# Will this change to a Trainium2 kernel pass its check?

The kernel runs 3 model parts in a row (whispe, codegen350, persimmon) on the 8 cores of one Trainium2 chip. It is written with Tile and Bass and kept as a source tree under src/, which a build step joins into one file. The check builds it, runs it in the instruction-level simulator with the race detector on, and compares the outputs with a reference. The source before the change passes.

## The change

~~~diff
--- a/src/codegen350/down.py
+++ b/src/codegen350/down.py
@@ -7,5 +7,5 @@
     pairs = [(k["c.mix"], k["c.wo"])] + [(k["c.hid"][:, m, :], k["c.wdn"][:, m, :]) for m in range(4)]
     for n, j in enumerate(tiles):
         down_tile(k, "c_down", banks[n], pairs, j, part[:, j, :])
-        send_partial(k, k["e.got1"][:, 1024 * j : 1024 * (j + 1)], part[:, j, :])
+        send_partial(k, k["e.got"][:, 1024 * j : 1024 * (j + 1)], part[:, j, :])
 
--- a/src/codegen350/hand_over.py
+++ b/src/codegen350/hand_over.py
@@ -5,7 +5,7 @@
     row(k, "c.bdn", k.ins["codegen350_b_down"])
 def total(k, rows, tiles, bank):
     k.live[f"c.total{rows.start}"] = ps = k.banks.f32("c_sum", bank, 2)
-    reduce_rows(k, ps[rows], [(j, partial(k, "e.got1", 1024 * j, 1024)) for j in tiles], rows, "c.bdn", (k["w.y"],))
+    reduce_rows(k, ps[rows], [(j, partial(k, "e.got", 1024 * j, 1024)) for j in tiles], rows, "c.bdn", (k["w.y"],))
 def store(k, rows):
     k.nc.scalar.copy(out=k["c.y"][rows, :], in_=k[f"c.total{rows.start}"][rows].rearrange("p a b -> p (a b)"))
 def to_rank0(k, rows, tiles):
--- a/src/codegen350/plan.py
+++ b/src/codegen350/plan.py
@@ -17,8 +17,8 @@
     Buffer("c.sin", (128, 512), BF16, "start", "c.qkv"),
 ]
 WORK = [
-    Buffer("c.angle", (128, 2, 4, 16), BF16, "start", "w.attend"),
-    Buffer("c.wide", (128, 2, 4, 128), BF16, "start", "w.attend"),
+    Buffer("c.angle", (128, 2, 4, 16), BF16, "w.attend", "w.out"),
+    Buffer("c.wide", (128, 2, 4, 128), BF16, "w.attend", "w.out"),
     Buffer("c.z", (64, 1024), BF16, "c.norm", "c.norm"),
     Buffer("c.hl", (128, 8, 64), BF16, "c.norm", "c.attend"),
     Buffer("c.raw", (128, 3, 512), BF16, "c.qkv", "c.qkv"),
--- a/src/common/kit.py
+++ b/src/common/kit.py
@@ -15,6 +15,10 @@
     def take(self, name):
         self.live[name] = self.arena.take(name)
         return self.live[name]
+    def take_rows(self, name, used):
+        tile = self.take(name)
+        self.nc.gpsimd.memset(tile[used:, :], 0.0)
+        return tile
     def __getitem__(self, name):
         return self.live[name]
     def local_rows(self, tile, source, tiles):
--- a/src/common/landing.py
+++ b/src/common/landing.py
@@ -4,8 +4,7 @@
     Buffer("e.mix", (128, 768), BF16, "start", "end"),
     Buffer("e.h0", (128, 4096), BF16, "start", "end"),
     Buffer("e.h1", (128, 2048), BF16, "start", "end"),
-    Buffer("e.got0", (128, 6144), BF16, "start", "end"),
-    Buffer("e.got1", (128, 4096), BF16, "start", "end"),
+    Buffer("e.got", (128, 6144), BF16, "start", "end"),
 ]
 BOXES = {"e.rows0": (8, 96, 1024), "e.rows1": (8, 64, 1024), "e.rows2": (8, 32, 2048)}
 SENDS = 28
--- a/src/common/stream.py
+++ b/src/common/stream.py
@@ -1,4 +1,5 @@
 from dataclasses import dataclass
+RING = 12
 @dataclass(frozen=True)
 class Load:
     buffer: str
@@ -6,13 +7,16 @@
     source: object
 class Stream:
     def __init__(self, kit):
-        self.kit = kit
+        self.kit, self.count = kit, 0
+        self.sems = [kit.tc.alloc_semaphore(f"stream{i}") for i in range(RING)]
     def run(self, loads):
         k = self.kit
         for one in loads:
-            if one.buffer not in k.live:
-                k.take(one.buffer)
-            k.nc.sync.dma_start(out=one.view(k[one.buffer]), in_=one.source(k.ins))
+            tile = k.live.get(one.buffer) or k.take(one.buffer)
+            sem = self.sems[self.count % RING]
+            self.count += 1
+            with k.tc.tile_critical(name=f"load_{one.buffer}", done={(sem, 16): [tile]}):
+                k.nc.sync.dma_start(out=one.view(tile), in_=one.source(k.ins)).then_inc(sem, 16)
 def blocked(name):
     return lambda ins: ins[name].rearrange("(p k) n -> p k n", k=8)
 def tall(name):
--- a/src/persimmon/config.py
+++ b/src/persimmon/config.py
@@ -3,5 +3,6 @@
 FIRST = 2
 WIDTH = 2048
 HIDDEN = 1024
+FIRST_COLUMN = 2048
 ROWS = slice(32, 64)
 
--- a/src/persimmon/down.py
+++ b/src/persimmon/down.py
@@ -1,6 +1,6 @@
 from src.common.ffn import down_tile
 from src.common.finish import send_partial
-from src.persimmon.config import TILES
+from src.persimmon.config import FIRST_COLUMN, TILES
 def run(k):
     part = k.take("p.part")
     for j in range(TILES):
@@ -9,5 +9,5 @@
             pairs = [(k["p.hid"][:, m, :], k[f"p.wdn{m // 2}"][:, m % 2, cols]) for m in range(8)]
             down_tile(k, "p_down", 4 + 2 * half if j == 0 else 2 * half, pairs, j, part[:, j, cols])
             at = 2048 * j + 1024 * half
-            send_partial(k, k["e.got0"][:, at : at + 1024], part[:, j, cols])
+            send_partial(k, k["e.got"][:, FIRST_COLUMN + at : FIRST_COLUMN + at + 1024], part[:, j, cols])
 
--- a/src/persimmon/finish.py
+++ b/src/persimmon/finish.py
@@ -1,14 +1,14 @@
 from src.common.finish import collect, reduce_rows
 from src.common.landing import partial
 from src.common.params import row
-from src.persimmon.config import FIRST, ROWS, TILES
+from src.persimmon.config import FIRST, FIRST_COLUMN, ROWS, TILES
 def load(k):
     row(k, "p.bdn", k.ins["persimmon_b_down"])
 def run(k):
     y, box = k.take("p.y"), k["e.rows2"]
     for half in range(2):
         cols, ps = slice(1024 * half, 1024 * (half + 1)), k.banks.f32("p_sum", 4 + 2 * half, 2)
-        parts = [(FIRST + i, partial(k, "e.got0", 2048 * i + 1024 * half, 1024)) for i in range(TILES)]
+        parts = [(FIRST + i, partial(k, "e.got", FIRST_COLUMN + 2048 * i + 1024 * half, 1024)) for i in range(TILES)]
         reduce_rows(k, ps[ROWS], parts, ROWS, "p.bdn", (k["c.y"],), cols.start)
         for n in range(2):
             at = slice(cols.start + 512 * n, cols.start + 512 * (n + 1))
--- a/src/persimmon/plan.py
+++ b/src/persimmon/plan.py
@@ -4,7 +4,7 @@
 SHARDS = {"persimmon_w_up": (None, AXES), "persimmon_b_up": (AXES,), "persimmon_w_down": (AXES, None)}
 WEIGHTS = [
     *(Buffer(f"p.wup{i}", (128, 4, 1024), BF16, "w.qkv", "p.up") for i in range(4)),
-    *(Buffer(f"p.wdn{i}", (128, 2, 2048), BF16, "w.up", "p.down") for i in range(4)),
+    *(Buffer(f"p.wdn{i}", (128, 2, 2048), BF16, "w.attend", "p.down") for i in range(4)),
 ]
 WORK = [
     Buffer("p.z", (64, 1024), BF16, "p.norm", "p.norm"),
--- a/src/schedule.py
+++ b/src/schedule.py
@@ -25,7 +25,7 @@
 from src.whispe import plan as w_plan
 from src.whispe import qkv as w_qkv
 STAGES = (
-    "start", "w.norm", "w.qkv", "w.attend", "w.out", "w.up", "w.down", "w.hand", "c.norm", "w.late", "c.qkv",
+    "start", "w.norm", "w.qkv", "w.values", "w.attend", "w.out", "w.up", "w.down", "w.hand", "c.norm", "w.late", "c.qkv",
     "c.attend", "c.up", "c.down", "c.hand", "p.norm", "c.late", "p.up", "p.down", "p.finish", "end",
 )
 LEAD, TRAIL = range(4), range(4, 6)
@@ -39,19 +39,21 @@
     w_norm.load(k)
     w_qkv.load(k)
     k.stream.run(w_plan.LOADS + c_plan.LOADS)
-    for name in ("w.xl", "w.hi", "w.lo", "w.y"):
-        k.nc.gpsimd.memset(k.take(name)[w.MINE :, :], 0.0)
-    k.local_rows(k["w.xl"], k.ins["whispe_x"], w.TILES)
+    k.local_rows(k.take_rows("w.xl", w.MINE), k.ins["whispe_x"], w.TILES)
     w_attend.prepare(k)
-    for one in (w_out.load, w_up.load, w_hand.load, c_rotary.load, c_norm.load, c_up.load, c_hand.load):
+    for one in (w_out.load, w_up.load, w_hand.load, c_norm.load, c_up.load, c_hand.load):
         one(k)
     for one in (p_norm.load, p_up.load, p_finish.load):
         one(k)
     k.consts.late()
+def behind_values(k):
+    k.stream.run(p_plan.DOWN_LOADS)
+    c_rotary.load(k)
 def run(k):
     w_norm.run(k, w_qkv.Projections(k).step)
     k.stream.run(p_plan.UP_LOADS)
-    w_attend.run(k)
+    w_attend.run(k, lambda: behind_values(k))
+    w_out.prepare(k)
     w_out.project(k, w.LEAD, 2)
     warm(k, 7, 10)
     w_out.norm(k, w.LEAD)
@@ -62,10 +64,10 @@
     w_out.norm(k, w.TRAIL)
     w_out.send(k, w.TRAIL, 4, "e.h1", "w.hl1")
     w_up.run(k, w.LEAD, "e.h0", 4, 2)
-    k.stream.run(p_plan.DOWN_LOADS)
     w_down.run(k, LEAD, (0, 2, 4, 6), lambda j: j != 0 and w_down.send(k, 0 if j == 1 else j, j + 1))
     w_up.run(k, w.TRAIL, "e.h1", 0, 4, later=True)()
     k.nc.scalar.preload_act_table_set(EXP_SET)
+    k.take_rows("w.y", w.MINE)
     w_hand.total(k, w.LEAD, LEAD, 2)
     c_norm.norm(k)
     w_down.run(k, TRAIL, (4, 6), lambda j: None)
@@ -73,7 +75,7 @@
     w_down.send(k, 4, 6)
     w_hand.store(k, w.LEAD)
     c_attend.prepare(k)
-    k.nc.gpsimd.memset(k.take("c.y")[c.MINE.stop :, :], 0.0)
+    k.take_rows("c.y", c.MINE.stop)
     warm(k, 7, 16)
     c_qkv.project(k, 4)
     store_lead = c_up.run(k, c.LEAD, 0)
--- a/src/whispe/attend.py
+++ b/src/whispe/attend.py
@@ -32,12 +32,13 @@
         for h in range(2):
             a.scores(i, h)
             yield
-def run(k):
+def run(k, behind_values):
     a = k["w.att"]
     k.take("w.mix")
     for n, _ in enumerate(scores(a, 0)):
         if n:
             qkv.values(k, n - 1, 3 + n)
+    behind_values()
     a.max_row(0)
     fills = [(h, pair) for pair in range(3) for h in range(2)]
     for c in range(3):
--- a/src/whispe/ffn_down.py
+++ b/src/whispe/ffn_down.py
@@ -9,5 +9,5 @@
         then(j)
 def send(k, lo, hi):
     part = k["w.part"][:, lo:hi, :].rearrange("p a b -> p (a b)")
-    send_partial(k, k["e.got0"][:, 1024 * lo : 1024 * hi], part)
+    send_partial(k, k["e.got"][:, 1024 * lo : 1024 * hi], part)
 
--- a/src/whispe/hand_over.py
+++ b/src/whispe/hand_over.py
@@ -5,7 +5,7 @@
     row(k, "w.bdn", k.ins["whispe_b_down"])
 def total(k, rows, tiles, bank):
     k.live[f"w.total{rows.start}"] = ps = k.banks.f32("w_sum", bank, 2)
-    parts = [(j, partial(k, "e.got0", 1024 * j, 1024)) for j in tiles]
+    parts = [(j, partial(k, "e.got", 1024 * j, 1024)) for j in tiles]
     reduce_rows(k, ps[rows], parts, rows, "w.bdn", (k["w.hi"], k["w.lo"]))
 def store(k, rows):
     k.nc.scalar.copy(out=k["w.y"][rows, :], in_=k[f"w.total{rows.start}"][rows].rearrange("p a b -> p (a b)"))
--- a/src/whispe/out_proj.py
+++ b/src/whispe/out_proj.py
@@ -3,10 +3,15 @@
 from src.common.params import add_row, columns, row
 from src.common.transpose import BLOCKS, turn_rows
 from src.common.types import ALU
+from src.whispe.config import MINE
 def load(k):
     row(k, "w.bo", k.ins["whispe_b_o"])
     columns(k, "w.gm", k.ins["whispe_g_m"], BLOCKS)
     columns(k, "w.bm", k.ins["whispe_b_m"], BLOCKS)
+def prepare(k):
+    k.take("w.z")
+    for name in ("w.hi", "w.lo"):
+        k.take_rows(name, MINE)
 def project(k, rows, bank):
     nc, wo, mixg = k.nc, k["w.wo"], mixed(k, rows.start, rows.stop)
     k.live[f"w.sum{rows.start}"] = ps = k.banks.f32("w_out", bank, 2)
@@ -17,8 +22,6 @@
         for r in range(8):
             nc.tensor.matmul(out, lhsT=mixg[:, r, :], rhs=wo[:, r, cols], start=False, stop=r == 7)
 def norm(k, rows):
-    if "w.z" not in k.live:
-        k.take("w.z")
     normalize(k, k["w.z"], k[f"w.sum{rows.start}"], rows)
 def send(k, rows, bank, landing, hl):
     own, ps = k.take(hl), k[f"w.sum{rows.start}"][rows].rearrange("p a b -> p (a b)")
--- a/src/whispe/plan.py
+++ b/src/whispe/plan.py
@@ -9,7 +9,7 @@
 WEIGHTS = [
     Buffer("w.wq", (128, 8, 128), BF16, "start", "w.qkv"),
     Buffer("w.wk", (128, 8, 128), BF16, "start", "w.qkv"),
-    Buffer("w.wv", (128, 8, 128), BF16, "start", "w.attend"),
+    Buffer("w.wv", (128, 8, 128), BF16, "start", "w.values"),
     Buffer("w.wo", (128, 8, 1024), BF16, "start", "w.out"),
     Buffer("w.wup", (128, 8, 512), BF16, "start", "w.late"),
     Buffer("w.wdn", (128, 4, 1024), BF16, "start", "w.late"),
@@ -18,20 +18,20 @@
     Buffer("w.x", (128, 6, 1024), BF16, "start", "w.norm"),
     Buffer("w.xl", (128, 1024), BF16, "start", "w.out"),
     Buffer("w.junk", (128, 1024), BF16, "start", "w.norm"),
-    Buffer("w.h", (128, 8, 768), BF16, "w.norm", "w.attend"),
+    Buffer("w.h", (128, 8, 768), BF16, "w.norm", "w.values"),
     Buffer("w.q", (128, 2, 768), BF16, "start", "w.attend"),
     Buffer("w.k", (128, 2, 768), BF16, "start", "w.attend"),
     Buffer("w.v", (128, 2, 6, 128), BF16, "start", "w.attend"),
     Buffer("w.p", (128, 2, 2, 6, 256), BF16, "w.attend", "w.attend"),
     Buffer("w.mix", (128, 768), BF16, "w.attend", "w.out"),
-    Buffer("w.hi", (128, 1024), BF16, "start", "w.late"),
-    Buffer("w.lo", (128, 1024), BF16, "start", "w.late"),
+    Buffer("w.hi", (128, 1024), BF16, "w.out", "w.late"),
+    Buffer("w.lo", (128, 1024), BF16, "w.out", "w.late"),
     Buffer("w.z", (96, 1024), BF16, "w.out", "w.out"),
     Buffer("w.hl0", (128, 8, 64), BF16, "w.out", "w.late"),
     Buffer("w.hl1", (128, 8, 32), BF16, "w.out", "w.late"),
     Buffer("w.hid", (128, 4, 768), BF16, "w.up", "w.late"),
     Buffer("w.part", (128, 6, 1024), BF16, "w.down", "w.late"),
-    Buffer("w.y", (128, 1024), BF16, "start", "c.late"),
+    Buffer("w.y", (128, 1024), BF16, "w.hand", "c.late"),
 ]
 LOADS = [
     Load("w.wk", whole, blocked("whispe_w_k")),
~~~

## Review

The diff merges e.got0 and e.got1 into e.got, changes lifetimes in three plan files, and moves loads and memsets in src/schedule.py. Starting from those schedule hunks: in which order does the run function take, load and use the buffers?

~~~text
$ cat -n src/schedule.py | sed -n '26,105p'
26	from src.whispe import qkv as w_qkv
27	STAGES = (
28	    "start", "w.norm", "w.qkv", "w.attend", "w.out", "w.up", "w.down", "w.hand", "c.norm", "w.late", "c.qkv",
29	    "c.attend", "c.up", "c.down", "c.hand", "p.norm", "c.late", "p.up", "p.down", "p.finish", "end",
30	)
31	LEAD, TRAIL = range(4), range(4, 6)
32	C_LEAD, C_TRAIL = range(2, 4), range(2)
33	def shards():
34	    return {**w_plan.SHARDS, **c_plan.SHARDS, **p_plan.SHARDS}
35	def buffers(tables):
36	    weights = [*w_plan.WEIGHTS, *c_plan.WEIGHTS, *p_plan.WEIGHTS]
37	    return [*tables, *landing.BUFFERS, *weights, *w_plan.WORK, *c_plan.WORK, *p_plan.WORK]
38	def load(k):
39	    w_norm.load(k)
40	    w_qkv.load(k)
41	    k.stream.run(w_plan.LOADS + c_plan.LOADS)
42	    for name in ("w.xl", "w.hi", "w.lo", "w.y"):
43	        k.nc.gpsimd.memset(k.take(name)[w.MINE :, :], 0.0)
44	    k.local_rows(k["w.xl"], k.ins["whispe_x"], w.TILES)
45	    w_attend.prepare(k)
46	    for one in (w_out.load, w_up.load, w_hand.load, c_rotary.load, c_norm.load, c_up.load, c_hand.load):
47	        one(k)
48	    for one in (p_norm.load, p_up.load, p_finish.load):
49	        one(k)
50	    k.consts.late()
51	def run(k):
52	    w_norm.run(k, w_qkv.Projections(k).step)
53	    k.stream.run(p_plan.UP_LOADS)
54	    w_attend.run(k)
55	    w_out.project(k, w.LEAD, 2)
56	    warm(k, 7, 10)
57	    w_out.norm(k, w.LEAD)
58	    w_out.send(k, w.LEAD, 4, "e.h0", "w.hl0")
59	    w_out.project(k, w.TRAIL, 0)
60	    c_rotary.tables(k)
61	    warm(k, 7, 10)
62	    w_out.norm(k, w.TRAIL)
63	    w_out.send(k, w.TRAIL, 4, "e.h1", "w.hl1")
64	    w_up.run(k, w.LEAD, "e.h0", 4, 2)
65	    k.stream.run(p_plan.DOWN_LOADS)
66	    w_down.run(k, LEAD, (0, 2, 4, 6), lambda j: j != 0 and w_down.send(k, 0 if j == 1 else j, j + 1))
67	    w_up.run(k, w.TRAIL, "e.h1", 0, 4, later=True)()
68	    k.nc.scalar.preload_act_table_set(EXP_SET)
69	    w_hand.total(k, w.LEAD, LEAD, 2)
70	    c_norm.norm(k)
71	    w_down.run(k, TRAIL, (4, 6), lambda j: None)
72	    c_norm.send(k, 0)
73	    w_down.send(k, 4, 6)
74	    w_hand.store(k, w.LEAD)
75	    c_attend.prepare(k)
76	    k.nc.gpsimd.memset(k.take("c.y")[c.MINE.stop :, :], 0.0)
77	    warm(k, 7, 16)
78	    c_qkv.project(k, 4)
79	    store_lead = c_up.run(k, c.LEAD, 0)
80	    c_qkv.values(k, 7)
81	    w_hand.total(k, w.TRAIL, TRAIL, 2)
82	    w_hand.store(k, w.TRAIL)
83	    w_hand.to_rank0(k, w.LEAD, LEAD)
84	    w_hand.to_rank0(k, w.TRAIL, TRAIL)
85	    c_attend.maxima(k, 1)
86	    c_attend.run(k, 1)
87	    store_lead()
88	    c_down.run(k, C_LEAD, (4, 6))
89	    k.nc.scalar.preload_act_table_set(EXP_SET)
90	    c_attend.maxima(k, 0)
91	    c_attend.run(k, 0)
92	    c_hand.total(k, c.LEAD, C_LEAD, 0)
93	    p_norm.norm(k)
94	    store_trail = c_up.run(k, c.TRAIL, 2)
95	    p_norm.send(k, 4)
96	    c_hand.store(k, c.LEAD)
97	    store_trail()
98	    c_down.run(k, C_TRAIL, (4, 6))
99	    p_up.prepare(k)
100	    p_up.run(k, (0,))
101	    c_hand.total(k, c.TRAIL, C_TRAIL, 6)
102	    c_hand.store(k, c.TRAIL)
103	    p_up.run(k, (1,))
104	    c_hand.to_rank0(k, c.LEAD, C_LEAD)
105	    c_hand.to_rank0(k, c.TRAIL, C_TRAIL)
~~~

The run function orders w_hand.total for LEAD at line 69 and for TRAIL at line 81, ahead of c_down at lines 88 and 98. The diff puts whispe, codegen350 and persimmon partials into one e.got: how does src/common land partials?

~~~text
$ grep -rnE . src/common/landing.py
1:from src.common.arena import Buffer
2:from src.common.types import BF16
3:BUFFERS = [
4:    Buffer("e.mix", (128, 768), BF16, "start", "end"),
5:    Buffer("e.h0", (128, 4096), BF16, "start", "end"),
6:    Buffer("e.h1", (128, 2048), BF16, "start", "end"),
7:    Buffer("e.got0", (128, 6144), BF16, "start", "end"),
8:    Buffer("e.got1", (128, 4096), BF16, "start", "end"),
9:]
10:BOXES = {"e.rows0": (8, 96, 1024), "e.rows1": (8, 64, 1024), "e.rows2": (8, 32, 2048)}
11:SENDS = 28
12:def allocate(k):
13:    for b in BUFFERS:
14:        k.take(b.name)
15:    for name, shape in BOXES.items():
16:        k.live[name] = k.nc.dram_tensor(name.replace(".", "_"), list(shape), BF16, addr_space="Shared")
17:    return [k[b.name][:] for b in BUFFERS] + [k[name][:, :, :] for name in BOXES]
18:def mixed(k, lo, hi):
19:    return k["e.mix"][:, 8 * lo : 8 * hi].rearrange("p (r c) -> p r c", r=8)
20:def hidden(k, name, rows):
21:    return k[name][:, : 64 * rows].rearrange("p (r b c) -> p r b c", r=8, b=8)
22:def partial(k, name, at, width):
23:    return k[name][:, at : at + width]
~~~

The sums go through reduce_rows and c_down sends through send_partial, both from src/common/finish.py. What does a send call, which tile does a sum read, and does it wait there?

~~~text
$ cat -n src/common/finish.py | sed -n '1,60p'
1	from src.common.params import add_row
2	from src.common.types import SLICE
3	def send_partial(k, got, part):
4	    k.exchange.scatter(got, part, "R (S t) c -> S (R t) c")
5	def reduce_rows(k, ps, parts, rows, bias, residuals, at=0):
6	    nc, sel = k.nc, k.consts.select
7	    for n in range(ps.shape[1]):
8	        wide = slice(512 * n, 512 * (n + 1))
9	        add_row(k, ps[:, n, :], bias, slice(at + wide.start, at + wide.stop), start=True, stop=False)
10	        for one in residuals:
11	            nc.tensor.matmul(ps[:, n, :], lhsT=k.consts.ident[:, rows], rhs=one[:, wide], start=False, stop=False)
12	        for i, (j, got) in enumerate(parts):
13	            nc.tensor.matmul(ps[:, n, :], lhsT=sel[:, j, rows], rhs=got[:, wide], start=False, stop=i == len(parts) - 1)
14	def collect(k, box, rows, at, out, first, tiles):
15	    k.exchange.gather(box[:, at, :], rows, "R p c -> S R p c")
16	    view = out.rearrange("(j r t) c -> j r t c", r=8, t=SLICE)
17	    for i in range(tiles):
18	        lo = at.start + i * SLICE
19	        k.nc.sync.dma_start(out=view[first + i], in_=box[:, lo : lo + SLICE, :])
~~~

src/common/finish.py lines 3 to 14 show send_partial calls k.exchange.scatter and reduce_rows multiplies slices of the landing tile directly, without an explicit wait there. src/common/landing.py line 1 imports Buffer from src/common/arena.py, which places the buffers by the lifetimes that the diff changes. How does the arena choose offsets?

~~~text
$ cat -n src/common/arena.py | sed -n '1,70p'
1	from dataclasses import dataclass
2	from concourse import mybir
3	ALIGN = 64
4	LIMIT = 190 * 1024
5	@dataclass(frozen=True)
6	class Buffer:
7	    name: str
8	    shape: tuple
9	    dtype: object
10	    born: str
11	    dies: str
12	    @property
13	    def size(self):
14	        n = 4 if self.dtype == mybir.dt.float32 else 2
15	        for d in self.shape[1:]:
16	            n *= d
17	        return -(-n // ALIGN) * ALIGN
18	def pack(buffers, stages):
19	    at = {s: i for i, s in enumerate(stages)}
20	    placed, where = [], {}
21	    for b in buffers:
22	        lo, hi = at[b.born], at[b.dies]
23	        assert lo <= hi, f"{b.name} dies before it is born"
24	        busy = sorted((o, o + s) for o, s, l, h in placed if l <= hi and lo <= h)
25	        spot = 0
26	        for start, end in busy:
27	            if start - spot >= b.size:
28	                break
29	            spot = max(spot, end)
30	        assert spot + b.size <= LIMIT, f"{b.name}: no room at {spot} for {b.size} bytes"
31	        assert b.name not in where, f"{b.name} is listed twice"
32	        placed.append((spot, b.size, lo, hi))
33	        where[b.name] = spot
34	    return where
35	class Arena:
36	    def __init__(self, pool, buffers, stages):
37	        self.pool = pool
38	        self.buffers = {b.name: b for b in buffers}
39	        self.where = pack(buffers, stages)
40	    def take(self, name):
41	        b = self.buffers[name]
42	        return self.pool.tile(list(b.shape), b.dtype, offset=self.where[name], name=name.replace(".", "_"))
~~~

src/common/arena.py lines 20 to 33 show first fit in list order: stage spans, sizes and list order decide sharing, and pack keeps no bytes for a use outside its span. src/schedule.py line 81 sums TRAIL after c_qkv.project at line 78, while the diff lists w.hi and w.lo as dead after w.late; other hazards are e.got reuse, ring semaphores and early loads. What spans and sizes does src/whispe/plan.py list?

~~~text
$ cat -n src/whispe/plan.py | sed -n '1,60p'
1	from src.common.arena import Buffer
2	from src.common.stream import Load, blocked, tall, whole
3	from src.common.types import AXES, BF16
4	SHARDS = {
5	    "whispe_w_q": (None, AXES), "whispe_w_k": (None, AXES), "whispe_w_v": (None, AXES),
6	    "whispe_b_q": (AXES,), "whispe_b_k": (AXES,), "whispe_b_v": (AXES,),
7	    "whispe_w_up": (None, AXES), "whispe_b_up": (AXES,), "whispe_w_down": (AXES, None),
8	}
9	WEIGHTS = [
10	    Buffer("w.wq", (128, 8, 128), BF16, "start", "w.qkv"),
11	    Buffer("w.wk", (128, 8, 128), BF16, "start", "w.qkv"),
12	    Buffer("w.wv", (128, 8, 128), BF16, "start", "w.attend"),
13	    Buffer("w.wo", (128, 8, 1024), BF16, "start", "w.out"),
14	    Buffer("w.wup", (128, 8, 512), BF16, "start", "w.late"),
15	    Buffer("w.wdn", (128, 4, 1024), BF16, "start", "w.late"),
16	]
17	WORK = [
18	    Buffer("w.x", (128, 6, 1024), BF16, "start", "w.norm"),
19	    Buffer("w.xl", (128, 1024), BF16, "start", "w.out"),
20	    Buffer("w.junk", (128, 1024), BF16, "start", "w.norm"),
21	    Buffer("w.h", (128, 8, 768), BF16, "w.norm", "w.attend"),
22	    Buffer("w.q", (128, 2, 768), BF16, "start", "w.attend"),
23	    Buffer("w.k", (128, 2, 768), BF16, "start", "w.attend"),
24	    Buffer("w.v", (128, 2, 6, 128), BF16, "start", "w.attend"),
25	    Buffer("w.p", (128, 2, 2, 6, 256), BF16, "w.attend", "w.attend"),
26	    Buffer("w.mix", (128, 768), BF16, "w.attend", "w.out"),
27	    Buffer("w.hi", (128, 1024), BF16, "start", "w.late"),
28	    Buffer("w.lo", (128, 1024), BF16, "start", "w.late"),
29	    Buffer("w.z", (96, 1024), BF16, "w.out", "w.out"),
30	    Buffer("w.hl0", (128, 8, 64), BF16, "w.out", "w.late"),
31	    Buffer("w.hl1", (128, 8, 32), BF16, "w.out", "w.late"),
32	    Buffer("w.hid", (128, 4, 768), BF16, "w.up", "w.late"),
33	    Buffer("w.part", (128, 6, 1024), BF16, "w.down", "w.late"),
34	    Buffer("w.y", (128, 1024), BF16, "start", "c.late"),
35	]
36	LOADS = [
37	    Load("w.wk", whole, blocked("whispe_w_k")),
38	    Load("w.wq", whole, blocked("whispe_w_q")),
39	    Load("w.wv", whole, blocked("whispe_w_v")),
40	    Load("w.wo", whole, tall("whispe_w_o")),
41	    Load("w.wup", whole, blocked("whispe_w_up")),
42	    Load("w.wdn", whole, tall("whispe_w_down")),
43	]
~~~

src/whispe/plan.py lines 27, 28 and 31 end w.hi, w.lo and w.hl1 at w.late, and line 34 ends w.y at c.late; in the diff w.hi and w.lo move from birth at start to w.out. The diff also changes src/codegen350/plan.py. Which codegen350 tiles are born at c.qkv or later, in which order and of which size, so that they could take the bytes of w.hi and w.lo?

~~~text
$ cat -n src/codegen350/plan.py | sed -n '1,60p'
1	from src.common.arena import Buffer
2	from src.common.stream import Load, blocked, tall, whole
3	from src.common.types import AXES, BF16
4	SHARDS = {
5	    "codegen350_w_q": (None, AXES), "codegen350_w_k": (None, AXES), "codegen350_w_v": (None, AXES),
6	    "codegen350_w_o": (AXES, None), "codegen350_w_up": (None, AXES), "codegen350_b_up": (AXES,),
7	    "codegen350_w_down": (AXES, None),
8	}
9	WEIGHTS = [
10	    Buffer("c.wq", (128, 8, 128), BF16, "start", "c.qkv"),
11	    Buffer("c.wk", (128, 8, 128), BF16, "start", "c.qkv"),
12	    Buffer("c.wv", (128, 8, 128), BF16, "start", "c.qkv"),
13	    Buffer("c.wo", (128, 1024), BF16, "start", "c.late"),
14	    Buffer("c.wup", (128, 8, 512), BF16, "start", "c.late"),
15	    Buffer("c.wdn", (128, 4, 1024), BF16, "start", "c.late"),
16	    Buffer("c.cos", (128, 512), BF16, "start", "c.qkv"),
17	    Buffer("c.sin", (128, 512), BF16, "start", "c.qkv"),
18	]
19	WORK = [
20	    Buffer("c.angle", (128, 2, 4, 16), BF16, "start", "w.attend"),
21	    Buffer("c.wide", (128, 2, 4, 128), BF16, "start", "w.attend"),
22	    Buffer("c.z", (64, 1024), BF16, "c.norm", "c.norm"),
23	    Buffer("c.hl", (128, 8, 64), BF16, "c.norm", "c.attend"),
24	    Buffer("c.raw", (128, 3, 512), BF16, "c.qkv", "c.qkv"),
25	    Buffer("c.turn", (128, 4, 512), BF16, "c.qkv", "c.qkv"),
26	    Buffer("c.q", (128, 2, 512), BF16, "w.late", "c.late"),
27	    Buffer("c.k", (128, 2, 512), BF16, "w.late", "c.late"),
28	    Buffer("c.v", (128, 2, 4, 128), BF16, "w.late", "c.late"),
29	    Buffer("c.p", (128, 2, 2, 4, 256), BF16, "c.attend", "c.late"),
30	    Buffer("c.mix", (128, 512), BF16, "c.attend", "c.late"),
31	    Buffer("c.hid", (128, 4, 512), BF16, "c.up", "c.late"),
32	    Buffer("c.part", (128, 4, 1024), BF16, "c.down", "c.late"),
33	    Buffer("c.y", (128, 1024), BF16, "w.late", "p.finish"),
34	]
35	LOADS = [
36	    Load("c.wq", whole, blocked("codegen350_w_q")),
37	    Load("c.wk", whole, blocked("codegen350_w_k")),
38	    Load("c.wv", whole, blocked("codegen350_w_v")),
39	    Load("c.wup", whole, blocked("codegen350_w_up")),
40	    Load("c.wo", whole, lambda ins: ins["codegen350_w_o"][:, :]),
41	    Load("c.wdn", whole, tall("codegen350_w_down")),
42	]
~~~

src/codegen350/plan.py lines 24, 25 and 31 show c.raw and c.turn born at c.qkv and c.hid at c.up, outside the listed span of w.hi and w.lo, though line 81 of src/schedule.py still sums TRAIL after them. buffers(tables) at src/schedule.py line 35 puts tables and persimmon first fit too. Which further Buffer entries and callers of buffers exist?

~~~text
$ grep -rnE 'Buffer\((f?"[^wce]|[^f"])|buffers\(|tables|tile_pool|Arena\(|e\.got|alloc_semaphore' src
src/main.py:14:    Buffer("k.ident", (128, 128), BF16, "start", "end"),
src/main.py:15:    Buffer("k.select", (128, 6, 96), BF16, "start", "end"),
src/main.py:16:    Buffer("k.swap", (128, 128), BF16, "start", "end"),
src/main.py:17:    Buffer("k.mask_q", (128, 128), BF16, "start", "end"),
src/main.py:18:    Buffer("k.mask_k", (128, 128), BF16, "start", "end"),
src/main.py:19:    Buffer("k.ones", (128, 512), BF16, "start", "end"),
src/main.py:20:    Buffer("k.rows", ROWS_SHAPE, BF16, "start", "end"),
src/main.py:26:        k = Kit(tc, tc.nc, ins, outs, Arena(sbuf, schedule.buffers(TABLES), schedule.STAGES), Banks(psum), small)
src/schedule.py:35:def buffers(tables):
src/schedule.py:37:    return [*tables, *landing.BUFFERS, *weights, *w_plan.WORK, *c_plan.WORK, *p_plan.WORK]
src/schedule.py:60:    c_rotary.tables(k)
src/common/landing.py:7:    Buffer("e.got0", (128, 6144), BF16, "start", "end"),
src/common/landing.py:8:    Buffer("e.got1", (128, 4096), BF16, "start", "end"),
src/whispe/ffn_down.py:12:    send_partial(k, k["e.got0"][:, 1024 * lo : 1024 * hi], part)
src/whispe/hand_over.py:8:    parts = [(j, partial(k, "e.got0", 1024 * j, 1024)) for j in tiles]
src/persimmon/down.py:12:            send_partial(k, k["e.got0"][:, at : at + 1024], part[:, j, cols])
src/persimmon/plan.py:6:    *(Buffer(f"p.wup{i}", (128, 4, 1024), BF16, "w.qkv", "p.up") for i in range(4)),
src/persimmon/plan.py:7:    *(Buffer(f"p.wdn{i}", (128, 2, 2048), BF16, "w.up", "p.down") for i in range(4)),
src/persimmon/plan.py:10:    Buffer("p.z", (64, 1024), BF16, "p.norm", "p.norm"),
src/persimmon/plan.py:11:    Buffer("p.zl", (128, 8, 32), BF16, "p.norm", "p.up"),
src/persimmon/plan.py:12:    Buffer("p.h", (128, 16, 256), BF16, "p.up", "p.up"),
src/persimmon/plan.py:13:    Buffer("p.relu", (128, 2, 256), F32, "p.up", "p.up"),
src/persimmon/plan.py:14:    Buffer("p.hid", (128, 8, 256), BF16, "p.up", "p.down"),
src/persimmon/plan.py:15:    Buffer("p.part", (128, 2, 2048), BF16, "p.down", "p.finish"),
src/persimmon/plan.py:16:    Buffer("p.y", (64, 2048), BF16, "p.finish", "p.finish"),
src/persimmon/finish.py:11:        parts = [(FIRST + i, partial(k, "e.got0", 2048 * i + 1024 * half, 1024)) for i in range(TILES)]
src/codegen350/down.py:10:        send_partial(k, k["e.got1"][:, 1024 * j : 1024 * (j + 1)], part[:, j, :])
src/codegen350/hand_over.py:8:    reduce_rows(k, ps[rows], [(j, partial(k, "e.got1", 1024 * j, 1024)) for j in tiles], rows, "c.bdn", (k["w.y"],))
src/codegen350/rotary.py:12:def tables(k):
~~~

The grep printed the persimmon entries and the table list. First fit with the new spans puts c.hl at 0 to 1024, w.hi at 1536 to 3584, w.lo at 3584 to 5632, c.raw at 1024 to 4096 and c.turn at 4096 to 8192 bytes above the start-to-end tables and e.mix, e.h0, e.h1 and e.got. Where does src take c.raw and c.turn, and where does it name w.hi and w.lo?

~~~text
$ grep -rnE '"c\.(raw|turn|hl)"|"w\.(hi|lo|y|wv|h|xl)"|turn_rows\(|def (project|values|rotate|split)|\.take\(' src
src/schedule.py:42:    for name in ("w.xl", "w.hi", "w.lo", "w.y"):
src/schedule.py:43:        k.nc.gpsimd.memset(k.take(name)[w.MINE :, :], 0.0)
src/schedule.py:44:    k.local_rows(k["w.xl"], k.ins["whispe_x"], w.TILES)
src/schedule.py:76:    k.nc.gpsimd.memset(k.take("c.y")[c.MINE.stop :, :], 0.0)
src/common/transpose.py:5:def turn_rows(k, name, bank, out, z, rows, send=None):
src/common/landing.py:14:        k.take(b.name)
src/common/kit.py:16:        self.live[name] = self.arena.take(name)
src/common/stream.py:14:                k.take(one.buffer)
src/common/consts.py:9:        self.ones = kit.take("k.ones")
src/common/consts.py:11:        kit.take("k.rows")
src/common/consts.py:23:        t = k.take(name)
src/common/attention.py:61:    def values(self, c, emit):
src/whispe/ffn_down.py:5:        k.take("w.part")
src/whispe/ffn_up.py:10:        k.take("w.hid")
src/whispe/norm_in.py:9:    x = k.take("w.x")
src/whispe/norm_in.py:28:    x, h, cols = k["w.x"], k["w.h"], slice(half * HALF, (half + 1) * HALF)
src/whispe/norm_in.py:41:    k.take("w.h")
src/whispe/norm_in.py:42:    k.take("w.junk")
src/whispe/hand_over.py:9:    reduce_rows(k, ps[rows], parts, rows, "w.bdn", (k["w.hi"], k["w.lo"]))
src/whispe/hand_over.py:11:    k.nc.scalar.copy(out=k["w.y"][rows, :], in_=k[f"w.total{rows.start}"][rows].rearrange("p a b -> p (a b)"))
src/whispe/hand_over.py:13:    collect(k, k["e.rows0"], k["w.y"][rows, :], rows, k.outs[0], tiles.start, len(tiles))
src/whispe/plan.py:12:    Buffer("w.wv", (128, 8, 128), BF16, "start", "w.attend"),
src/whispe/plan.py:19:    Buffer("w.xl", (128, 1024), BF16, "start", "w.out"),
src/whispe/plan.py:21:    Buffer("w.h", (128, 8, 768), BF16, "w.norm", "w.attend"),
src/whispe/plan.py:27:    Buffer("w.hi", (128, 1024), BF16, "start", "w.late"),
src/whispe/plan.py:28:    Buffer("w.lo", (128, 1024), BF16, "start", "w.late"),
src/whispe/plan.py:34:    Buffer("w.y", (128, 1024), BF16, "start", "c.late"),
src/whispe/plan.py:39:    Load("w.wv", whole, blocked("whispe_w_v")),
src/whispe/out_proj.py:10:def project(k, rows, bank):
src/whispe/out_proj.py:16:        nc.tensor.matmul(out, lhsT=k.consts.ident[:, rows], rhs=k["w.xl"][:, cols], start=False, stop=False)
src/whispe/out_proj.py:21:        k.take("w.z")
src/whispe/out_proj.py:24:    own, ps = k.take(hl), k[f"w.sum{rows.start}"][rows].rearrange("p a b -> p (a b)")
src/whispe/out_proj.py:26:    turn_rows(k, "w_turn2", bank, own, k["w.z"], rows, lambda half: k.exchange.gather_blocks(to, own[:], half))
src/whispe/out_proj.py:27:    k.nc.scalar.copy(out=k["w.hi"][rows, :], in_=ps)
src/whispe/out_proj.py:28:    k.nc.vector.tensor_tensor(out=k["w.lo"][rows, :], in0=ps, in1=k["w.hi"][rows, :], op=ALU.subtract)
src/whispe/attend.py:9:        k.take(f"w.{x}")
src/whispe/attend.py:10:    k.take("w.p")
src/whispe/attend.py:37:    k.take("w.mix")
src/whispe/qkv.py:17:            k.nc.tensor.matmul(ps, lhsT=k[f"w.w{x}"][:, kb, :], rhs=k["w.h"][:, kb, cols], start=kb == 0, stop=kb == 7)
src/whispe/qkv.py:24:def values(k, third, bank):
(65 lines in all)
~~~

src/whispe/hand_over.py line 9 reads w.hi and w.lo through reduce_rows, and src/whispe/out_proj.py lines 27 and 28 write them; the 40 printed lines did not reach the codegen350 takes of c.raw and c.turn. Under src/codegen350, which function takes c.raw, c.turn and c.hid, and which engines write and read them?

~~~text
$ grep -rnE 'take\(|raw|turn\b|"c\.turn|^def |c\.hid' src/codegen350
src/codegen350/down.py:3:def run(k, tiles, banks):
src/codegen350/down.py:5:        k.take("c.part")
src/codegen350/down.py:7:    pairs = [(k["c.mix"], k["c.wo"])] + [(k["c.hid"][:, m, :], k["c.wdn"][:, m, :]) for m in range(4)]
src/codegen350/ffn_up.py:6:def load(k):
src/codegen350/ffn_up.py:8:def run(k, rows, bank):
src/codegen350/ffn_up.py:9:    if "c.hid" not in k.live:
src/codegen350/ffn_up.py:10:        k.take("c.hid")
src/codegen350/ffn_up.py:13:    positions = k["c.hid"][:, :, 8 * rows.start : 8 * rows.stop]
src/codegen350/ffn_up.py:14:    return up(k, "c_up", hidden(k, "e.h0", 64)[:, :, :, rows], k["c.wup"], positions, bank, 4, emit, later=True)
src/codegen350/norm_in.py:6:def load(k):
src/codegen350/norm_in.py:9:def norm(k):
src/codegen350/norm_in.py:10:    normalize(k, k.take("c.z"), k["w.total0"], MINE)
src/codegen350/norm_in.py:11:def send(k, bank):
src/codegen350/norm_in.py:12:    own, to = k.take("c.hl"), hidden(k, "e.h0", 64)
src/codegen350/norm_in.py:13:    turn_rows(k, "c_turn", bank, own, k["c.z"], MINE, lambda half: k.exchange.gather_blocks(to, own[:], half))
src/codegen350/hand_over.py:4:def load(k):
src/codegen350/hand_over.py:6:def total(k, rows, tiles, bank):
src/codegen350/hand_over.py:9:def store(k, rows):
src/codegen350/hand_over.py:11:def to_rank0(k, rows, tiles):
src/codegen350/plan.py:24:    Buffer("c.raw", (128, 3, 512), BF16, "c.qkv", "c.qkv"),
src/codegen350/plan.py:25:    Buffer("c.turn", (128, 4, 512), BF16, "c.qkv", "c.qkv"),
src/codegen350/plan.py:31:    Buffer("c.hid", (128, 4, 512), BF16, "c.up", "c.late"),
src/codegen350/attend.py:5:def prepare(k):
src/codegen350/attend.py:7:        k.take(f"c.{x}")
src/codegen350/attend.py:11:def maxima(k, c):
src/codegen350/attend.py:15:            k.take(name)
src/codegen350/attend.py:21:def run(k, c):
src/codegen350/rotary.py:3:def load(k):
src/codegen350/rotary.py:4:    nc, angle, wide = k.nc, k.take("c.angle"), k.take("c.wide")
src/codegen350/rotary.py:12:def tables(k):
src/codegen350/rotary.py:17:        k.nc.vector.tensor_copy(out=k.take(f"c.{x}")[:], in_=ps[:].rearrange("p a b -> p (a b)"))
src/codegen350/rotary.py:18:def turn(k, raw, pair, out, bank):
src/codegen350/rotary.py:21:    nc.tensor.matmul(ps[:, 0, :], lhsT=k.consts.swap[:], rhs=raw, start=True, stop=True)
src/codegen350/rotary.py:22:    nc.vector.tensor_tensor(out=one, in0=raw, in1=k["c.cos"][:], op=ALU.mult)
src/codegen350/qkv.py:2:from src.codegen350.rotary import turn
src/codegen350/qkv.py:6:def project(k, bank):
src/codegen350/qkv.py:7:    nc, h, scratch, raw = k.nc, hidden(k, "e.h0", 64), k.take("c.turn"), k.take("c.raw")
src/codegen350/qkv.py:14:        own = raw[:, i, :].rearrange("p (j s t) -> p s j t", s=8, t=SLICE)
src/codegen350/qkv.py:21:            turn(k, raw[:, i, :], (scratch[:, 2 * i, :], scratch[:, 2 * i + 1, :]), k[f"c.{x}"], bank - 2 + i)
src/codegen350/qkv.py:22:def values(k, bank):
(41 lines in all)
~~~

src/codegen350/qkv.py line 7 takes c.turn and c.raw in project, called at src/schedule.py line 78, before w.hi and w.lo are read at line 81; the writing engine of c.raw was not printed, though rotary.py line 21 multiplies raw on nc.tensor. From arena.py line 42, how does the pool's tile call treat an offset that overlaps a live tile?

~~~text
$ grep -rnE 'overlap|offset: *(int|Optional)|already released|released tile|use after|stale|deadlock|cycle' lib/concourse
(library or docs, not printed)
~~~

The printed lines of lib/concourse did not show the pool's rule for overlapping offsets. The w.lo and c.raw or c.turn conflict still needs it. Do the docs pages say what happens when a tile is taken at an offset over another tile that is still used later?

~~~text
$ grep -rnE 'offset=.*(tile|pool)|(tile|pool).*offset=|overlapping (tile|slot|addr|range)|tile release|release.*(tile|slot)|(tile|slot).*deadlock|deadlock.*(tile|slot)|done=\{' docs
(library or docs, not printed)
~~~

The grep pointed to docs/trainium-docs/programming-models/02-tile.md line 48: a placed tile may overlap another, and its first write waits for tiles written earlier there; the printed line stops before the end of that wait. Until what does it wait, and what follows when the older tile is read after the new one is written, as w.lo after c.turn?

~~~text
$ cat -n docs/trainium-docs/programming-models/02-tile.md | sed -n '46,125p'
(library or docs, not printed)
~~~

02-tile.md lines 48 and 62 bear on the question: a tile placed with offset= holds its first write until earlier-written tiles that share those bytes have been used for the last time, and an instruction that reads one of two tiles on the same bytes and writes the other ends the compile in a deadlock. Line 81 uses banks from 2, which qkv.py line 21 also uses at bank - 2 + i with bank 4. Does the check of the changed kernel meet that cycle?

## Verdict

1. The change merges e.got, brings DOWN_LOADS forward, delays the rotary load, rings load semaphores and moves w.hi and w.lo from birth at start to w.out, both still ending at w.late.
2. Earlier birth at start made first fit avoid the start weights, wq, wk and wv. Now arena.py lines 24 to 31 give, above the common tables and e.mix, e.h0, e.h1 and e.got: w.mix 0-1536, w.hi 1536-3584, w.lo 3584-5632. At c.qkv these count as dead: c.hl 0-1024, c.raw 1024-4096, c.turn 4096-8192.
3. schedule.py line 81 still sums TRAIL after line 78; hand_over.py line 9 reads w.hi and w.lo there. qkv.py line 7 takes c.turn and c.raw at line 78. By 02-tile.md line 48 their first writes wait for that sum.
4. The sum takes two banks from 2. project has bank 4 and rotary turns in bank - 2 + i, so bank 2 first holds a turn that reads c.raw. The sum likely waits for that turn, the turn for c.raw, and c.raw for the sum: a cycle.
5. e.got: codegen350 columns 2048-4095 replace partials summed at line 69; c_norm.send follows that sum, but the exchange's waits were not read, so this is open. The ring semaphores, the placement over w.h, which now ends at w.values, and the LIMIT (ROWS_SHAPE unread) stay open, with less weight.
6. The cycle weighs most: deadlock.

Forecast: deadlock.

## The check

~~~text
tile_stack_whispe_codegen350_persimmon.py: 40 modules, 1174 lines
E   concourse.bass_interp.DeadlockException: Deadlock detected!
E   Tile c_raw_1173 (needed by I-1209, InstTensorCopy from src/codegen350/qkv.py:19) is waiting for a slot of tag 'offset=34432 bytes=3072 bufs=1 align_bytes=32' of pool 'arena' (bufs=1); live tiles on the bytes of that tag's free slots: w_hi_779, w_lo_781.
E   If tiles on the same bytes must be live at the same time, give one of them other bytes, for example with offset= or a larger ring window.
Core 0 deadlocked waiting for tile slot c_raw_1173 (space=SB, bytes=393216, tag=Some("offset=34432 bytes=3072 bufs=1 align_bytes=32_arena_95")) in I-1209
(cores stuck: [0]; every core's waits and its program are in check.log)
1 failed
~~~

## Finding the cause

The output names c_raw_1173, needed by the copy at src/codegen350/qkv.py line 19, with w_hi_779 and w_lo_781 live on its bytes, so the forecast deadlock at the build is confirmed. Which waiting instructions does check.log list for c_raw, w_hi and w_lo, and at which source lines?

~~~text
$ grep -rnE 'hand_over.py|qkv.py:(1|2)[0-9]|w_hi_779|w_lo_781|w_sum|c_turn_' check.log
2:Core 0, ins I-1211, InstMatmult from src/codegen350/rotary.py:21 deadlocked waiting for instruction I-1209, InstTensorCopy from src/codegen350/qkv.py:19 to complete in instruction I-1211
3:Core 0, ins I-1212, InstTensorTensor from src/codegen350/rotary.py:22 deadlocked waiting for instruction I-1209, InstTensorCopy from src/codegen350/qkv.py:19 to complete in instruction I-1212
11:Core 0, ins I-1216, InstTensorCopy from src/codegen350/qkv.py:17 deadlocked waiting for instruction I-1215, InstTensorTensor from src/codegen350/rotary.py:26 to start in instruction I-1216
12:Core 0, ins I-1218, InstMatmult from src/codegen350/rotary.py:21 deadlocked waiting for instruction I-1216, InstTensorCopy from src/codegen350/qkv.py:17 to complete in instruction I-1218
14:Core 0, ins I-1219, InstTensorTensor from src/codegen350/rotary.py:22 deadlocked waiting for instruction I-1216, InstTensorCopy from src/codegen350/qkv.py:17 to complete in instruction I-1219
22:Core 0, ins I-1223, InstTensorCopy from src/codegen350/qkv.py:19 deadlocked waiting for instruction I-1209, InstTensorCopy from src/codegen350/qkv.py:19 to start in instruction I-1223
142:Core 0, ins I-1259, InstMatmult from src/codegen350/qkv.py:25 deadlocked waiting for instruction I-1223, InstTensorCopy from src/codegen350/qkv.py:19 to complete in instruction I-1259
143:Core 0, ins I-1259, InstMatmult from src/codegen350/qkv.py:25 deadlocked waiting for instruction I-1257, InstMatmult from src/common/ffn.py:19 to start in instruction I-1259
144:Core 0, ins I-1260, InstMatmult from src/codegen350/qkv.py:25 deadlocked waiting for instruction I-1223, InstTensorCopy from src/codegen350/qkv.py:19 to complete in instruction I-1260
145:Core 0, ins I-1260, InstMatmult from src/codegen350/qkv.py:25 deadlocked waiting for instruction I-1259, InstMatmult from src/codegen350/qkv.py:25 to start in instruction I-1260
146:Core 0, ins I-1261, InstMatmult from src/codegen350/qkv.py:25 deadlocked waiting for instruction I-1223, InstTensorCopy from src/codegen350/qkv.py:19 to complete in instruction I-1261
147:Core 0, ins I-1261, InstMatmult from src/codegen350/qkv.py:25 deadlocked waiting for instruction I-1260, InstMatmult from src/codegen350/qkv.py:25 to start in instruction I-1261
148:Core 0, ins I-1261, InstMatmult from src/codegen350/qkv.py:25 deadlocked waiting for instruction I-1259, InstMatmult from src/codegen350/qkv.py:25 to start in instruction I-1261
149:Core 0, ins I-1262, InstMatmult from src/codegen350/qkv.py:25 deadlocked waiting for instruction I-1223, InstTensorCopy from src/codegen350/qkv.py:19 to complete in instruction I-1262
150:Core 0, ins I-1262, InstMatmult from src/codegen350/qkv.py:25 deadlocked waiting for instruction I-1260, InstMatmult from src/codegen350/qkv.py:25 to start in instruction I-1262
151:Core 0, ins I-1262, InstMatmult from src/codegen350/qkv.py:25 deadlocked waiting for instruction I-1259, InstMatmult from src/codegen350/qkv.py:25 to start in instruction I-1262
[cut]
~~~

check.log line 163 shows nc.tensor's sum row waiting behind qkv.py line 25, hence nc.tensor keeps source order there. The plans print w.y as ended at c.late, though src/schedule.py line 101 follows p_up.run at line 100. In src/persimmon, where are the p.up tiles taken and written, and on which banks?

~~~text
$ grep -rnE 'take\(|p\.(h|hid|relu|zl)"|bank|^def |range\(' src/persimmon
src/persimmon/down.py:4:def run(k):
src/persimmon/down.py:5:    part = k.take("p.part")
src/persimmon/down.py:6:    for j in range(TILES):
src/persimmon/down.py:7:        for half in range(2):
src/persimmon/down.py:9:            pairs = [(k["p.hid"][:, m, :], k[f"p.wdn{m // 2}"][:, m % 2, cols]) for m in range(8)]
src/persimmon/ffn_up.py:5:def load(k):
src/persimmon/ffn_up.py:7:def spread(k, kb):
src/persimmon/ffn_up.py:10:    out = k["p.h"][:, kb, :].rearrange("p (s c) -> p s c", s=8)
src/persimmon/ffn_up.py:14:def prepare(k):
src/persimmon/ffn_up.py:15:    for name in ("p.relu", "p.h", "p.hid"):
src/persimmon/ffn_up.py:16:        k.take(name)
src/persimmon/ffn_up.py:17:def run(k, passes):
src/persimmon/ffn_up.py:18:    nc, relu, h, hid = k.nc, k["p.relu"], k["p.h"], k["p.hid"]
src/persimmon/ffn_up.py:20:        ps = k.banks.f32("p_up", first // 2, 2)
src/persimmon/ffn_up.py:21:        for kb in range(16):
src/persimmon/ffn_up.py:24:            for i in range(4):
src/persimmon/ffn_up.py:30:        for i in range(4):
src/persimmon/ffn_up.py:32:            pre = ps[:, i // 2, 256 * (i % 2) : 256 * (i % 2 + 1)].rearrange(split, s=8, t=SLICE)
src/persimmon/ffn_up.py:33:            r = relu[:, m % 2, :].rearrange(split, s=8, t=SLICE)
src/persimmon/ffn_up.py:35:            nc.vector.tensor_tensor(out=hid[:, m, :].rearrange("p (j s t) -> p s j t", s=8, t=SLICE), in0=r, in1=r, op=ALU.mult)
src/persimmon/norm_in.py:6:def load(k):
src/persimmon/norm_in.py:9:        k.nc.gpsimd.dma_start(out=t[:], in_=k.ins[f"persimmon_{x}_m"].rearrange("(h p k) -> p h k", h=2, k=BLOCKS))
src/persimmon/norm_in.py:10:def norm(k):
src/persimmon/norm_in.py:11:    normalize(k, k.take("p.z"), k[f"c.total{ROWS.start}"], ROWS)
src/persimmon/norm_in.py:12:def send(k, bank):
src/persimmon/norm_in.py:13:    own, to = k.take("p.zl"), hidden(k, "e.h1", 32)
src/persimmon/norm_in.py:14:    turn_rows(k, "p_turn", bank, own, k["p.z"], ROWS, lambda half: k.exchange.gather_blocks(to, own[:], half))
src/persimmon/plan.py:6:    *(Buffer(f"p.wup{i}", (128, 4, 1024), BF16, "w.qkv", "p.up") for i in range(4)),
src/persimmon/plan.py:7:    *(Buffer(f"p.wdn{i}", (128, 2, 2048), BF16, "w.attend", "p.down") for i in range(4)),
src/persimmon/plan.py:11:    Buffer("p.zl", (128, 8, 32), BF16, "p.norm", "p.up"),
src/persimmon/plan.py:12:    Buffer("p.h", (128, 16, 256), BF16, "p.up", "p.up"),
src/persimmon/plan.py:13:    Buffer("p.relu", (128, 2, 256), F32, "p.up", "p.up"),
src/persimmon/plan.py:14:    Buffer("p.hid", (128, 8, 256), BF16, "p.up", "p.down"),
src/persimmon/plan.py:18:def _up(i):
src/persimmon/plan.py:21:        rows = ins["persimmon_w_up"].rearrange("(h p k) n -> h p k n", h=2, k=8)
src/persimmon/plan.py:24:def _down(i):
src/persimmon/plan.py:25:    return Load(f"p.wdn{i}", whole, lambda ins: ins["persimmon_w_down"].rearrange("(m p) n -> p m n", p=128)[:, 2 * i : 2 * i + 2, :])
src/persimmon/plan.py:26:UP_LOADS = [_up(i) for i in range(4)]
src/persimmon/plan.py:27:DOWN_LOADS = [_down(i) for i in range(4)]
src/persimmon/finish.py:5:def load(k):
(46 lines in all)
~~~

ffn_up.py lines 20 and 35 show p_up on banks from first // 2 and nc.vector writing p.hid; no printed line makes the line 101 sum wait for that write. The message and check.log lines 142 and 163 point to src/codegen350/qkv.py lines 19 and 25. On which engines and banks do project and values touch raw?

~~~text
$ cat -n src/codegen350/qkv.py | sed -n '1,30p'
1	from src.codegen350.config import TILES
2	from src.codegen350.rotary import turn
3	from src.common.ffn import scale_block
4	from src.common.landing import hidden
5	from src.common.types import PARTS, SLICE
6	def project(k, bank):
7	    nc, h, scratch, raw = k.nc, hidden(k, "e.h0", 64), k.take("c.turn"), k.take("c.raw")
8	    ps = [k.banks.f32(f"c_{x}", bank + i) for i, x in enumerate("qkv")]
9	    for kb in range(8):
10	        scale_block(k, h, kb, k["c.ga"], k["c.ba"])
11	        for i, x in enumerate("qkv"):
12	            nc.tensor.matmul(ps[i][:, 0, :], lhsT=k[f"c.w{x}"][:, kb, :], rhs=h[:, :, kb, :], start=kb == 0, stop=kb == 7)
13	    for i, x in enumerate("qkv"):
14	        own = raw[:, i, :].rearrange("p (j s t) -> p s j t", s=8, t=SLICE)
15	        got = ps[i][:, 0, :].rearrange("p (s j t) -> p s j t", s=8, t=SLICE)
16	        if x == "k":
17	            nc.vector.tensor_copy(out=own, in_=got)
18	        else:
19	            nc.scalar.copy(out=own, in_=got)
20	        if x != "v":
21	            turn(k, raw[:, i, :], (scratch[:, 2 * i, :], scratch[:, 2 * i + 1, :]), k[f"c.{x}"], bank - 2 + i)
22	def values(k, bank):
23	    nc, vt, v = k.nc, k.banks.bf16("c_vt", bank, [PARTS, TILES, PARTS]), k["c.v"]
24	    for j in range(TILES):
25	        nc.tensor.transpose(vt[:, j, :], k["c.raw"][:, 2, PARTS * j : PARTS * (j + 1)], k.consts.ident[:])
26	    nc.scalar.copy(out=v[:, 0, :, :64], in_=vt[:, :, :64])
27	    nc.scalar.copy(out=v[:, 1, :, 64:], in_=vt[:, :, 64:])
~~~

qkv.py lines 17 to 25 answer: nc.scalar and nc.vector write raw, turn uses bank - 2 + i, and nc.tensor transposes raw in values. The left-over hazard of the early loads is p.wdn0 and p.wdn1 on the bytes of w.h. The diff changes src/whispe/attend.py, so are the values calls complete before behind_values?

~~~text
$ cat -n src/whispe/attend.py | sed -n '1,58p'
1	from src.common.attention import Attention
2	from src.common.landing import mixed
3	from src.common.types import ALU
4	from src.whispe import qkv
5	from src.whispe.config import LEAD, TOKENS, TRAIL
6	BANKS = {"s": (0, 2), "st": (4, 5), "av": 6, "row": 7}
7	def prepare(k):
8	    for x in "qkv":
9	        k.take(f"w.{x}")
10	    k.take("w.p")
11	    k.live["w.att"] = Attention(k, "w", TOKENS, False, BANKS)
12	    k["w.att"].prepare()
13	def owners(k, c):
14	    lead = c < 2
15	    n = 64 if lead else 32
16	    side = k["w.mix"][:, : 8 * 64] if lead else k["w.mix"][:, 8 * 64 :]
17	    view = side.rearrange("p (s j t) -> p j s t", s=8, t=16)
18	    j = 2 * c if lead else 0
19	    return view[:, j : j + 2]
20	def send(k, rows, n):
21	    src = k["w.mix"][:, 8 * rows.start : 8 * rows.stop]
22	    k.exchange.scatter(mixed(k, rows.start, rows.stop), src, "R p (S c) -> S p R c")
23	def emitter(k, c):
24	    def emit(h, mixed_rows, rec):
25	        own, split = owners(k, c)[64 * h : 64 * h + 64], "p (j s t) -> p j s t"
26	        k.nc.vector.tensor_tensor(
27	            out=own, in0=mixed_rows.rearrange(split, s=8, t=16), in1=rec.rearrange(split, s=8, t=16), op=ALU.mult
28	        )
29	    return emit
30	def scores(a, c):
31	    for i in (2 * c, 2 * c + 1):
32	        for h in range(2):
33	            a.scores(i, h)
34	            yield
35	def run(k, behind_values):
36	    a = k["w.att"]
37	    k.take("w.mix")
38	    for n, _ in enumerate(scores(a, 0)):
39	        if n:
40	            qkv.values(k, n - 1, 3 + n)
41	    behind_values()
42	    a.max_row(0)
43	    fills = [(h, pair) for pair in range(3) for h in range(2)]
44	    for c in range(3):
45	        ahead = scores(a, c + 1) if c < 2 else iter(())
46	        for n, (h, pair) in enumerate(fills[2 * (c > 0) :]):
47	            a.weights(c, h, pair)
48	            next(ahead, None)
49	        if c < 2:
50	            a.max_row(c + 1)
51	            for h, pair in fills[:2]:
52	                a.weights(c + 1, h, pair)
53	        a.values(c, emitter(k, c))
54	        if c == 1:
55	            send(k, LEAD, 64)
56	    send(k, TRAIL, 32)
~~~

attend.py lines 30 to 41 answer: scores yields four times, values runs for n - 1 from 0 to 2, and behind_values follows. The ring of twelve semaphores in the diff serves 12 + 4 + 4 loads with the count 16 each, so eight semaphores are used twice. 02-tile.md line 140 points to done=; is that count counted per section or from the start of the run?

~~~text
$ cat -n docs/trainium-docs/programming-models/02-tile.md | sed -n '124,175p'
(library or docs, not printed)
~~~

02-tile.md lines 147, 157 and 174 answer: values listed in done= are counted from where the section begins, and an increment of a listed semaphore is held until the count of the section before is complete, unless it comes from another core. The loads are this core's own DMAs, so sharing a semaphore does not shift a count. The e.got reuse across cores stays open; check.log line 182 points to src/common/exchange.py line 7. Which semaphore does a scatter use, and what does its wait acquire?

~~~text
$ cat -n src/common/exchange.py | sed -n '1,50p'
1	from src.common.types import CORES, GROUP
2	class Exchange:
3	    def __init__(self, kit, handle):
4	        self.kit, self.handle, self.left = kit, handle, list(handle.sems)
5	    def _send(self, dst, src, **how):
6	        sem = self.left.pop(0)
7	        inc = self.handle.remote_dma_broadcast_einops(dst, src, remote_sem=sem, **how)
8	        self.handle.wait_inc(sem, inc, acquire=[dst])
9	    def gather(self, dst, src, pattern="R p c -> S p R c"):
10	        self._send(dst, src, repeat=pattern)
11	    def gather_blocks(self, dst, src, half):
12	        n = src.shape[1] // 2
13	        at = slice(n * half, n * (half + 1))
14	        self._send(dst[:, :, at, :].rearrange("p r b c -> p r (b c)"), src[:, at, :].rearrange("p b c -> p (b c)"), repeat="R p c -> S p R c")
15	    def scatter(self, dst, src, pattern):
16	        self._send(dst, src, rearrange=pattern)
17	def open_exchange(tc, landings, sends):
18	    return tc.collective(replica_groups=GROUP, shared_outs=landings, sems=sends)
~~~

src/common/exchange.py lines 5 to 8 show one semaphore per send and an acquire of the destination, so e.got reuse likely rests on the data flow through c_norm.send and p_norm.send in src/schedule.py. The first fit order of plan.py shows c.raw moving off w.hi and w.lo once these last through c.qkv. Does the check then pass, or does another hazard appear?

c_raw_1173, needed by the copy at src/codegen350/qkv.py line 19, waits for w_hi_779 and w_lo_781 on its bytes. The plan ends both at w.late, but w_hand.total for TRAIL reads them through hand_over.py line 9 after c_qkv.project has written c.raw. Moving their birth from start to w.out in src/whispe/plan.py put them at 1536 to 3584 and 3584 to 5632 above the common tables; c.raw at 1024 to 4096 overlaps both and c.turn at 4096 to 8192 overlaps w.lo. c.raw waits for the last use, the TRAIL sum; the sum stands behind the transposes at qkv.py line 25 on nc.tensor (check.log line 163), and these wait for c.raw's copies (line 142). The cycle closes.

~~~diff
--- a/src/whispe/plan.py
+++ b/src/whispe/plan.py
@@ -24,8 +24,8 @@
     Buffer("w.v", (128, 2, 6, 128), BF16, "start", "w.attend"),
     Buffer("w.p", (128, 2, 2, 6, 256), BF16, "w.attend", "w.attend"),
     Buffer("w.mix", (128, 768), BF16, "w.attend", "w.out"),
-    Buffer("w.hi", (128, 1024), BF16, "w.out", "w.late"),
-    Buffer("w.lo", (128, 1024), BF16, "w.out", "w.late"),
+    Buffer("w.hi", (128, 1024), BF16, "w.out", "c.qkv"),
+    Buffer("w.lo", (128, 1024), BF16, "w.out", "c.qkv"),
     Buffer("w.z", (96, 1024), BF16, "w.out", "w.out"),
     Buffer("w.hl0", (128, 8, 64), BF16, "w.out", "w.late"),
     Buffer("w.hl1", (128, 8, 32), BF16, "w.out", "w.late"),
~~~

The check likely passes. First fit puts c.raw at 5632 to 8704 and c.turn at 14336 to 18432, off w.hi and w.lo, so the copies in project no longer wait for the TRAIL sum. c.p keeps 1024 to 9216, and c_attend.run writes it after that sum.

~~~text
tile_stack_whispe_codegen350_persimmon.py: 40 modules, 1174 lines
Relative error of output 0 in the simulator: 3.464e-03
Relative error of output 1 in the simulator: 4.919e-03
Relative error of output 2 in the simulator: 5.699e-03
1 passed
~~~

## Why

The change moved the birth of w.hi and w.lo in src/whispe/plan.py from start to w.out and kept their end at w.late, so first fit in src/common/arena.py gave c.raw bytes of both. In the printed src/schedule.py, c_qkv.project, which writes c.raw, stands at line 78, ahead of the TRAIL sum at line 81, which reads both. The build deadlocked: c_raw_1173, needed by I-1209, waited for a slot with w_hi_779 and w_lo_781 live on its bytes. With both ends at c.qkv the check passed. The runs do not isolate whether bank 2 or the nc.tensor queue held the sum, nor c.raw's overlap from c.turn's. With the TRAIL sum behind project, the plan that put c.raw on bytes of w.hi and w.lo failed, and the plans that kept them apart passed.

Read before the verdict: src/schedule.py:26-105, src/common/finish.py:1-60, src/common/arena.py:1-70, src/whispe/plan.py:1-60, src/codegen350/plan.py:1-60, docs/trainium-docs/programming-models/02-tile.md:46-125.
